# Will this change to a Trainium2 kernel pass its check?

The kernel runs 3 model parts in a row (tinystar, lstm, stablelm) on the 8 cores of one Trainium2 chip. It is written with Tile and Bass and kept as a source tree under src/, which a build step joins into one file. The check builds it, runs it in the instruction-level simulator with the race detector on, and compares the outputs with a reference. The source before the change passes.

## The change

~~~diff
--- a/src/common/order.py
+++ b/src/common/order.py
@@ -1,11 +1,11 @@
 from concourse import mybir
 from src.common.types import BANK_F32, F32, P
+SYNC = mybir.DependencyInfo(mybir.DependencyClass.Sync, mybir.DependencyReason.DATA)
 HAND = {mybir.EngineType.PE, mybir.EngineType.Activation, mybir.EngineType.DVE}
 def by_hand(tc, engines=HAND):
     return tc.manual_schedule(engines=engines)
 def after(tc, later, earlier, why):
-    sync = mybir.DependencyInfo(mybir.DependencyClass.Sync, mybir.DependencyReason.DATA)
-    tc.add_manual_dep(later.ins, earlier.ins.name, sync, reason=why)
+    tc.add_manual_dep(later.ins, earlier.ins.name, SYNC, reason=why)
 def keep_warm(env, bank, count):
     scratch = env.arena.bank(bank, [P, BANK_F32], F32, "warm")
     for _ in range(count):
--- a/src/common/stream.py
+++ b/src/common/stream.py
@@ -1,20 +1,27 @@
-RING = 8
+from src.common.order import SYNC
+RING, DEPTH = 2, 3
 class Stream:
     def __init__(self, env):
-        self.env, self.count = env, 0
+        self.env, self.count, self.gate = env, 0, None
         self.ring = [env.tc.alloc_semaphore(f"stream{i}") for i in range(RING)]
-    def issue(self, loads, limit=None):
-        for n, (tile, parts) in enumerate(loads, 1):
+    def hold(self, inst):
+        self.gate = inst
+    def issue(self, loads):
+        for tile, parts in loads:
+            pieces = [piece for part in parts for piece in cut(*part)]
             sem = self.ring[self.count % RING]
             self.count += 1
-            with self.env.tc.tile_critical(done={(sem, 16 * sum(cuts for _, _, cuts in parts)): [tile]}):
-                for part, source, cuts in parts:
-                    size = part.shape[1] // cuts
-                    for i in range(cuts):
-                        at = slice(i * size, (i + 1) * size)
-                        self.env.nc.sync.dma_start(out=part[:, at], in_=source[:, at]).then_inc(sem, 16)
-            if n == limit:
-                return
+            with self.env.tc.tile_critical(done={(sem, 16 * len(pieces)): [tile]}):
+                if self.gate is not None:
+                    self.env.tc.add_manual_dep(self.env.tc.active_crit_inst, self.gate.ins.name, SYNC, reason="stream hold")
+                    self.gate = None
+                for n, (out, source) in enumerate(pieces):
+                    if n >= DEPTH:
+                        self.env.nc.sync.wait_ge(sem, 16 * (n - DEPTH + 1))
+                    self.env.nc.sync.dma_start(out=out, in_=source).then_inc(sem, 16)
+def cut(part, source, cuts):
+    size = part.shape[1] // cuts
+    return [(part[:, i * size : (i + 1) * size], source[:, i * size : (i + 1) * size]) for i in range(cuts)]
 def blocks(source):
     return source.rearrange("(k p) n -> p k n", p=128)
 
--- a/src/lstm/layer.py
+++ b/src/lstm/layer.py
@@ -34,10 +34,12 @@
         return lambda k: self.trail[:, k, (i - 1) * c.SEQS : i * c.SEQS]
     def open_pair(self, m):
         self.gates = Gates(self.env, self.w, m)
-    def drive(self, m):
-        self.gates.drive(self.x, range(4))
-    def step(self, i):
-        state = advance(self.env, self.gates.recur(i, self.state(i)), self.cell)
+    def drive(self, **which):
+        return self.gates.drive(self.x, **which)
+    def recur(self, i):
+        return self.gates.recur(i, self.state(i))
+    def step(self, i, gates=None):
+        state = advance(self.env, gates or self.recur(i), self.cell)
         self.env.exchange.gather(self.trail[:, :, i * c.SEQS : (i + 1) * c.SEQS], state[:])
     def whole(self, j, banks):
         return WholeBlock(self.env, self.w, j, banks)
--- a/src/lstm/step.py
+++ b/src/lstm/step.py
@@ -8,14 +8,20 @@
         for i, acc in enumerate(self.acc):
             env.nc.tensor.matmul(acc[:], lhsT=w.gates[:], rhs=w.pick[:, 2 * i : 2 * i + 2, :], start=True, stop=True)
     def add(self, out, lhs, rhs):
-        self.env.nc.tensor.matmul(out, lhsT=lhs, rhs=rhs, start=False, stop=True, skip_group_check=True)
-    def drive(self, x, gates):
-        for g in gates:
+        return self.env.nc.tensor.matmul(out, lhsT=lhs, rhs=rhs, start=False, stop=True, skip_group_check=True)
+    def drive(self, x, steps=2, first=0):
+        if steps == 2:
+            runs = [(x[h][:, slot : slot + n], slice(at * c.CHUNK, (at + n) * c.CHUNK)) for h, slot, n, at in c.runs(3 * self.pair, 3)]
+        else:
+            runs = []
+            for at, n in ((0, 64), (64, 32)) if not first else ((96, 32), (128, 64)):
+                (h, slot, _, _), off = c.runs(3 * self.pair + at // c.CHUNK, 1)[0], at % c.CHUNK
+                runs.append((x[h][:, slot : slot + 1, :, off : off + n], slice(at, at + n)))
+        for g in range(4):
             for k in range(c.KB):
-                for half, slot, n, before in c.runs(3 * self.pair, 3):
-                    cols = slice(before * c.CHUNK, (before + n) * c.CHUNK)
-                    src = x[half][:, slot : slot + n, k % c.X_BLOCKS, :]
-                    self.add(self.acc[g // 2][:, g % 2, cols], self.w.w_in[:, k, g, :], src)
+                for src, cols in runs:
+                    last = self.add(self.acc[g // 2][:, g % 2, cols], self.w.w_in[:, k, g, :], src[:, :, k % c.X_BLOCKS, :])
+        return last
     def recur(self, i, state):
         cols = slice((i % 2) * c.SEQS, (i % 2 + 1) * c.SEQS)
         for g in range(4):
--- a/src/schedule.py
+++ b/src/schedule.py
@@ -33,18 +33,21 @@
 def tokens(env, tiny, lstm, stable, ins, homes):
     w, stream = tiny.w, env.stream
     tiny.begin(ins)
-    for loads in (w[0].attention_loads, w[0].up_loads, w[0].down_loads, w[1].attention_loads):
+    stream.issue(w[0].query_loads())
+    stream.hold(tiny.project(0))
+    for loads in (w[0].out_loads, w[0].up_loads, w[0].down_loads, w[1].query_loads, w[1].out_loads):
         stream.issue(loads())
-    tiny.attention(0)
+    tiny.attend(0)
     lstm.begin()
     stable.begin()
     stream.issue(w[1].up_loads())
     tiny.mlp_up(0)
     stream.issue(w[1].down_loads())
     tiny.mlp_down(0)
+    stream.hold(tiny.project(1))
     stream.issue(lstm.w.gate_loads())
     stream.issue(lstm.w.out_loads())
-    tiny.attention(1)
+    tiny.attend(1)
     env.exchange.open(lstm.shared() + stable.shared() + homes, 14)
     stream.issue(stable.w.qkv_loads())
     tiny.mlp_up(1)
@@ -52,19 +55,19 @@
 def steps(env, tiny, lstm, stable, y0, y1, outs):
     nc = env.nc
     keys = stable.keys.turn()
-    def fill(chain, budget):
-        while budget > 0:
-            cost = next(chain, None) if chain else None
+    def run(chain, spare):
+        for cost in chain:
+            if cost is None:
+                break
             if cost == "keys":
-                for _ in keys:
-                    pass
-                continue
-            if cost is None:
-                chain = None
-                cost = next(keys, None)
+                turn(1e9)
+        turn(spare)
+    def turn(spare):
+        while spare > 0:
+            cost = next(keys, None)
             if cost is None:
                 return
-            budget -= cost
+            spare -= cost
     def store_x(x):
         nc.scalar.dma_start(out=outs[1][0:P, :], in_=x[:, 0:1024])
     with by_hand(env.tc):
@@ -75,27 +78,27 @@
         store_tokens(env, y0, outs[0])
         stable.open()
         lstm.open_pair(0)
-        lstm.drive(0)
-        env.nc.scalar.preload_act_table_set("exp_and_others")
-        lstm.step(0)
-        fill(None, GAP + 1.5)
+        first = lstm.recur(0)
+        nc.scalar.preload_act_table_set("exp_and_others")
+        env.stream.hold(lstm.drive(steps=1, first=0))
+        stable.keys.begin()
+        lstm.step(0, first)
+        lstm.drive(steps=1, first=1)
+        turn(2.5)
         lstm.step(1)
         block = lstm.whole(0, (4, 5))
         block.residual(lstm.x)
         chain = stable.chain(block, store_x, lstm.trail, outs[2])
         lstm.open_pair(1)
-        lstm.drive(1)
-        fill(None, 1.5)
+        lstm.drive()
         for i in range(2, lstm_config.STEPS):
             lstm.step(i)
             if i % 2 and i + 1 < lstm_config.STEPS:
                 lstm.open_pair((i + 1) // 2)
-                lstm.drive((i + 1) // 2)
-                fill(chain, GAP - 1.0)
-            else:
-                fill(chain, GAP + 1.0)
-        for _ in range(40):
-            fill(chain, 1.0)
+                lstm.drive()
+            run(chain, 1.8)
+        for _ in range(6):
+            run(chain, 0.0)
     finish_rows(env, lstm, y1, outs[1])
 def finish_rows(env, lstm, y1, out):
     nc, arena = env.nc, env.arena
--- a/src/stablelm/attend.py
+++ b/src/stablelm/attend.py
@@ -5,16 +5,17 @@
 def scores(env, qz, kts):
     nc, arena = env.nc, env.arena
     sc = arena.tile("s.sc", [P, 2, 2, c.SEQS], F32)
+    columns = qz[:].rearrange("p h r b -> p (h r) b")
     for n, bank in enumerate(RAW_BANKS):
-        raw = arena.bank(bank, [P, PER_BANK, 2, 8], F32, "raw")
+        raw = arena.bank(bank, [P, 2, 8, PER_BANK], F32, "raw")
         for i in range(PER_BANK):
             b = n * PER_BANK + i
             for blk in range(2):
                 lhs = kts[b // c.PER][:, b % c.PER, blk, :]
-                nc.tensor.matmul(raw[:, i, blk, :], lhsT=lhs, rhs=qz[:, b].rearrange("p h r -> p (h r)"), start=True, stop=True)
+                nc.tensor.matmul(raw[:, blk, :, i], lhsT=lhs, rhs=columns[:, :, b], start=True, stop=True)
             if i % 16 == 15:
                 yield 1.0
-        picked = raw[:].rearrange("p b k (h r) -> p h k r b", h=c.HEADS)
+        picked = raw[:].rearrange("p k (h r) b -> p h k r b", h=c.HEADS)
         seqs = slice(n * PER_BANK, (n + 1) * PER_BANK)
         for h in range(c.HEADS):
             rows = slice(32 * h, 32 * h + 32)
@@ -54,7 +55,6 @@
     return p, pnew
 def turn_weights(env, p, pz):
     nc = env.nc
-    to = pz[:].rearrange("p b k h r -> p h k r b")
     for k in range(2):
         turned = env.arena.bank(5 - k, [P, 2, P], BF16, "pt")
         for r in range(2):
@@ -62,18 +62,19 @@
         for h in range(c.HEADS):
             rows = slice(32 * h, 32 * h + 32)
             if k:
-                nc.scalar.copy(to[rows, h, k], turned[rows])
+                nc.scalar.copy(pz[rows, k, h], turned[rows])
             else:
-                nc.vector.tensor_copy(to[rows, h, k], turned[rows])
+                nc.vector.tensor_copy(pz[rows, k, h], turned[rows])
 def products(env, vs, pz):
     nc, out = env.nc, []
+    columns = pz[:].rearrange("p k h r b -> p k (h r) b")
     for n in range(2):
-        acc = env.arena.bank(6 + n, [P, 64, c.HEADS, 2], F32, "pv")
+        acc = env.arena.bank(6 + n, [P, 8, 64], F32, "pv")
         for i in range(64):
             b = 64 * n + i
             for blk in range(2):
                 v = vs[b // c.PER][:, b % c.PER, blk * P : (blk + 1) * P]
-                nc.tensor.matmul(acc[:, i], lhsT=v, rhs=pz[:, b, blk].rearrange("p h r -> p (h r)"), start=blk == 0, stop=blk == 1)
+                nc.tensor.matmul(acc[:, :, i], lhsT=v, rhs=columns[:, blk, :, b], start=blk == 0, stop=blk == 1)
             if i % 16 == 15:
                 yield 1.0
         out.append(acc)
@@ -94,7 +95,7 @@
     mix = arena.tile("s.mix", [P, 2, c.SEQS], BF16)
     for n, acc in enumerate(accs):
         seqs = slice(64 * n, 64 * n + 64)
-        by_head = acc[:].rearrange("p b h r -> p h r b")
+        by_head = acc[:].rearrange("p (h r) b -> p h r b", h=c.HEADS)
         nc.scalar.copy(odd[:, :, seqs], by_head[64:128, :, 1])
         nc.vector.tensor_add(half[:, :, seqs], half[:, :, seqs], by_head[0:64, :, 0])
         for par in range(2):
--- a/src/stablelm/layer.py
+++ b/src/stablelm/layer.py
@@ -13,7 +13,7 @@
     def begin(self):
         self.w.biases()
     def open(self):
-        self.qz = self.env.arena.tile("s.qz", [P, c.SEQS, c.HEADS, 2], BF16)
+        self.qz = self.env.arena.tile("s.qz", [P, c.HEADS, 2, c.SEQS], BF16)
         self.env.nc.gpsimd.memset(self.qz[:], 0.0)
     def chain(self, block, store_x, trail, out):
         env, nc, w = self.env, self.env.nc, self.w
@@ -43,7 +43,7 @@
         self.keys.limit = c.PIECES
         yield "keys"
         sc = yield from attend.scores(env, self.qz, self.keys.kt)
-        pz = env.arena.tile("s.pz", [P, c.SEQS, 2, c.HEADS, 2], BF16)
+        pz = env.arena.tile("s.pz", [P, 2, c.HEADS, 2, c.SEQS], BF16)
         nc.gpsimd.memset(pz[:], 0.0)
         self.load_values(vs, values, c.PIECES)
         env.stream.issue(w.out_loads())
--- a/src/stablelm/load.py
+++ b/src/stablelm/load.py
@@ -42,10 +42,11 @@
         load = cache_piece(self.env, self.past, f"s.k{i % c.KEY_RING}", i)
         self.raw[i] = load[0]
         self.env.stream.issue([load])
+    def begin(self):
+        for i in range(c.KEY_RING):
+            self.load(i)
     def turn(self):
         env, nc = self.env, self.env.nc
-        for i in range(c.KEY_RING):
-            self.load(i)
         for i in range(c.PIECES):
             while i >= self.limit:
                 yield None
@@ -55,7 +56,7 @@
                 for b in range(4):
                     for blk in range(2):
                         nc.tensor.transpose(turned[:, b, blk, :], self.raw[i][:, 4 * n + b, blk * P : (blk + 1) * P], env.consts.ident[:])
-                if n % 2:
+                if (i * (c.PER // 4) + n) % 3 == 2:
                     nc.scalar.copy(kt[:, 4 * n : 4 * n + 4], turned[:])
                 else:
                     nc.vector.tensor_copy(kt[:, 4 * n : 4 * n + 4], turned[:])
--- a/src/stablelm/qkv.py
+++ b/src/stablelm/qkv.py
@@ -61,7 +61,6 @@
     return dup
 def turn_queries(env, dup, qz):
     nc = env.nc
-    to = qz[:].rearrange("p b h r -> p r h b")
     for i in range(2):
         turned = env.arena.bank(BANKS[i], [P, 2, P], BF16, "qt")
         for h in range(2):
@@ -70,7 +69,7 @@
         for r in range(2):
             rows = slice(64 * r, 64 * r + 64)
             if i:
-                nc.scalar.copy(to[rows, r, heads], turned[rows])
+                nc.scalar.copy(qz[rows, heads, r], turned[rows])
             else:
-                nc.vector.tensor_copy(to[rows, r, heads], turned[rows])
+                nc.vector.tensor_copy(qz[rows, heads, r], turned[rows])
 
--- a/src/tinystar/config.py
+++ b/src/tinystar/config.py
@@ -12,6 +12,7 @@
 GROUP = 4
 GROUPS = HEADS // GROUP
 MASK_ROW, PEAK_ROW = 64, 96
-COL = dict(g_a=(0, KB, P), b_a=(12, KB, P), b_k=(24, 1, HEAD), b_v=(26, 1, HEAD), g_m=(28, KB, P), b_m=(40, KB, P), b_up=(52, HB, P))
+COL = dict(g_a=(0, KB, P), b_a=(12, KB, P), b_k=(24, 1, HEAD), b_v=(26, 1, HEAD), g_m=(0, KB, P), b_m=(12, KB, P), b_up=(24, HB, P))
+STACKS = ("g_a", "b_a", "b_k", "b_v"), ("g_m", "b_m", "b_up")
 ROW = dict(b_q=0, b_o=32, b_down=64)
 
--- a/src/tinystar/layer.py
+++ b/src/tinystar/layer.py
@@ -30,36 +30,43 @@
     def begin(self, ins):
         env = self.env
         self.x = load_tokens(env, ins["tinystar_x"])
+        env.biases = Biases(env, ins)
         query_rows(env, self.q)
-        env.biases = Biases(env, ins)
-        env.biases.turn()
+        self.masks = triangles(env)
         env.nc.gpsimd.memset(self.v[:, :, c.HEAD :], 1.0)
-        self.masks = triangles(env)
-        key_rows(env, self.kv, self.own)
-    def attention(self, l):
+    def project(self, l):
         env, w, x, q, own, raw = self.env, self.w[l], self.x, self.q, self.own, self.raw[l]
         with by_hand(env.tc):
-            keep_warm(env, 2, 12)
-            env.nc.gpsimd.memset(q[c.PEAK_ROW : c.PEAK_ROW + 1], 0.0)
+            keep_warm(env, 2, 16)
+            if not l:
+                env.biases.turn(0)
             h = norm(env, x, w, "g_a", "b_a")
             keys_values(env, w, h, own)
             env.exchange.gather(raw[:].rearrange("e r two t -> e r (two t)"), own[0 : c.HEAD].rearrange("e two t -> e (two t)"))
             queries(env, w, h, q)
+            env.nc.gpsimd.memset(q[c.PEAK_ROW : c.PEAK_ROW + 1], 0.0)
+            if not l:
+                key_rows(env, self.kv, own)
+                env.biases.turn(1)
             env.nc.scalar.preload_act_table_set("natural_log_exp_and_others")
-            out = env.arena.tile("t.mix", [P, c.KB, P], BF16)
-            att = Attention(env, q, self.kv, own, self.masks, self.v, out)
+            self.mixed = env.arena.tile("t.mix", [P, c.KB, P], BF16)
+            self.att = Attention(env, q, self.kv, own, self.masks, self.v, self.mixed)
             for g in range(c.GROUPS):
-                att.peak_own(g)
-            keep_warm(env, 6, 6)
+                self.att.peak_own(g)
+            keep_warm(env, 6, 10)
             for half in range(2):
-                env.nc.vector.tensor_copy(self.kv[0 : c.HEAD, 0, half], raw[:, :, 0, half * c.CHUNK : (half + 1) * c.CHUNK])
+                there = env.nc.vector.tensor_copy(self.kv[0 : c.HEAD, 0, half], raw[:, :, 0, half * c.CHUNK : (half + 1) * c.CHUNK])
             turn_values(env, raw, own, self.v)
-            att.run()
-            add_product(env, x, lambda b: out[:, b, :], lambda b, cols: w.o[:, b, cols], c.KB, env.biases.row("b_o", l))
+        return there
+    def attend(self, l):
+        env, w = self.env, self.w[l]
+        with by_hand(env.tc):
+            self.att.run()
+            add_product(env, self.x, lambda b: self.mixed[:, b, :], lambda b, cols: w.o[:, b, cols], c.KB, env.biases.row("b_o", l))
     def mlp_up(self, l):
         env, w = self.env, self.w[l]
         with by_hand(env.tc):
-            keep_warm(env, 5, 14)
+            keep_warm(env, 5, 16)
             h = norm(env, self.x, w, "g_m", "b_m")
             env.nc.scalar.preload_act_table_set("gelu_apprx_tanh_and_others")
             self.hid = env.arena.tile("t.hid", [P, c.HB, P], BF16)
--- a/src/tinystar/load.py
+++ b/src/tinystar/load.py
@@ -6,7 +6,7 @@
     raw = arena.tile("t.xin", [P, c.WIDTH], BF16)
     for i in range(2):
         rows = env.ds(env.pid * c.CHUNK + i * c.TOKENS // 2, c.CHUNK)
-        nc.scalar.dma_start(out=raw[i * c.CHUNK : (i + 1) * c.CHUNK, :], in_=x_in[rows, :])
+        nc.sync.dma_start(out=raw[i * c.CHUNK : (i + 1) * c.CHUNK, :], in_=x_in[rows, :])
     x = arena.tile("t.x", [P, c.WIDTH], F32)
     nc.vector.tensor_copy(x[:], raw[:])
     return x
@@ -14,22 +14,28 @@
     def __init__(self, env, ins):
         nc, arena, self.env = env.nc, env.arena, env
         get = lambda name: ins["tinystar_" + name]
-        self.stack = arena.tile("t.stack", [P, P], BF16)
-        nc.gpsimd.memset(self.stack[:], 0.0)
-        for name, (at, n, width) in c.COL.items():
-            rows = get(name).rearrange("l (n p) -> (l n) p", p=width)
-            nc.scalar.dma_start(out=self.stack[at : at + c.LAYERS * n, 0:width], in_=rows)
         self.rows = arena.tile("t.rows", [P, c.LAYERS, c.WIDTH], BF16)
-        for name, at in c.ROW.items():
-            nc.scalar.dma_start(out=self.rows[at : at + 1], in_=get(name).unsqueeze(0))
-        self.cols = arena.tile("t.cols", [P, P], F32)
-    def turn(self):
+        self.stacks, self.cols = [], []
+        for i, names in enumerate(c.STACKS):
+            stack = arena.tile(f"t.stack{i}", [P, P], BF16)
+            nc.gpsimd.memset(stack[:], 0.0)
+            for name in names:
+                at, n, width = c.COL[name]
+                rows = get(name).rearrange("l (n p) -> (l n) p", p=width)
+                nc.scalar.dma_start(out=stack[at : at + c.LAYERS * n, 0:width], in_=rows)
+            self.stacks.append(stack)
+            self.cols.append(arena.tile(f"t.cols{i}", [P, P], F32))
+            for name in ("b_q", "b_o") if i == 0 else ("b_down",):
+                at = c.ROW[name]
+                nc.scalar.dma_start(out=self.rows[at : at + 1], in_=get(name).unsqueeze(0))
+    def turn(self, i):
         turned = self.env.arena.bank(7, [P, P], BF16, "cols")
-        self.env.nc.tensor.transpose(turned[:], self.stack[:], self.env.consts.ident[:])
-        self.env.nc.vector.tensor_copy(self.cols[:], turned[:])
+        self.env.nc.tensor.transpose(turned[:], self.stacks[i][:], self.env.consts.ident[:])
+        self.env.nc.vector.tensor_copy(self.cols[i][:], turned[:])
     def col(self, name, l):
         at, n, width = c.COL[name]
-        return self.cols[0:width, at + l * n : at + (l + 1) * n]
+        cols = next(t for t, names in zip(self.cols, c.STACKS) if name in names)
+        return cols[0:width, at + l * n : at + (l + 1) * n]
     def row(self, name, l):
         at = slice(c.ROW[name], c.ROW[name] + 1)
         return self.rows[at, l], self.env.consts.ones[at]
@@ -37,24 +43,26 @@
     def __init__(self, env, ins, l):
         self.env, self.l = env, l
         self.source = lambda name: ins["tinystar_" + name][l]
-    def attention_loads(self):
+    def query_loads(self):
         arena, w, l = self.env.arena, self.source, self.l
         self.kv = arena.tile(f"t.wkv{l}", [P, 2, c.KB, c.HEAD], BF16)
         yield self.kv, [(self.kv[:, i], blocks(w(name)), 1) for i, name in enumerate(("w_k", "w_v"))]
         self.q = arena.tile(f"t.wq{l}", [P, c.KB, c.WIDTH], BF16)
-        yield self.q, [(self.q[:], blocks(w("w_q")), 6)]
+        yield self.q, [(self.q[:], blocks(w("w_q")), 3)]
+    def out_loads(self):
+        arena, w, l = self.env.arena, self.source, self.l
         self.o = arena.tile(f"t.wo{l}", [P, c.KB, c.WIDTH], BF16)
-        yield self.o, [(self.o[:], blocks(w("w_o")), 6)]
+        yield self.o, [(self.o[:], blocks(w("w_o")), 3)]
     def up_loads(self):
         self.up = []
         for i in range(c.PIECES):
             t = self.env.arena.tile(f"t.wup{self.l}.{i}", [P, c.HIDDEN], BF16)
             self.up.append(t)
-            yield t, [(t[:], self.source("w_up")[i * P : (i + 1) * P, :], 3)]
+            yield t, [(t[:], self.source("w_up")[i * P : (i + 1) * P, :], 2)]
     def down_loads(self):
         self.down, n = [], c.DOWN_BLOCKS * P
         for i in range(c.PIECES):
             t = self.env.arena.tile(f"t.wdown{self.l}.{i}", [P, c.DOWN_BLOCKS, c.WIDTH], BF16)
             self.down.append(t)
-            yield t, [(t[:], blocks(self.source("w_down")[i * n : (i + 1) * n, :]), 4)]
+            yield t, [(t[:], blocks(self.source("w_down")[i * n : (i + 1) * n, :]), 2)]
 
--- a/src/tinystar/plan.py
+++ b/src/tinystar/plan.py
@@ -19,8 +19,10 @@
         Region("t.raw0", 8 * 256 * 2, "begin", "t0.att"),
         Region("t.raw1", 8 * 256 * 2, "begin", "t1.att"),
         Region("t.rows", c.LAYERS * c.WIDTH * 2, "begin", "t1.down"),
-        Region("t.cols", 128 * 4, "begin", "t1.down"),
-        Region("t.stack", 128 * 2, "begin", "begin"),
+        Region("t.cols0", 128 * 4, "begin", "t1.down"),
+        Region("t.cols1", 128 * 4, "begin", "t1.down"),
+        Region("t.stack0", 128 * 2, "begin", "begin"),
+        Region("t.stack1", 128 * 2, "begin", "begin"),
         Region("t.out", c.WIDTH * 2, "hand", "early"),
     ]
     out += [Region(f"t.p{i}", 1024, "begin", "t1.att") for i in range(6)]
~~~

## Review

Which files of the source tree hold the stream, the arena and the regions, the exchange and the schedule?

~~~text
$ wc -l src/*
    1 src/NAME
  206 src/build.py
   56 src/common/arena.py
   27 src/common/consts.py
   12 src/common/env.py
   33 src/common/exchange.py
   36 src/common/norm.py
   12 src/common/order.py
   19 src/common/stream.py
   10 src/common/types.py
   19 src/lstm/config.py
   48 src/lstm/layer.py
   45 src/lstm/load.py
   51 src/lstm/output.py
   25 src/lstm/plan.py
   40 src/lstm/step.py
   11 src/main.py
  122 src/schedule.py
  102 src/stablelm/attend.py
   14 src/stablelm/config.py
   76 src/stablelm/layer.py
   66 src/stablelm/load.py
   38 src/stablelm/plan.py
   75 src/stablelm/qkv.py
  139 src/tinystar/attend.py
   16 src/tinystar/config.py
   74 src/tinystar/layer.py
   59 src/tinystar/load.py
   39 src/tinystar/masks.py
   14 src/tinystar/mlp.py
   38 src/tinystar/plan.py
   38 src/tinystar/project.py
 1561 total
~~~

The listing showed src/common/stream.py, src/common/arena.py, the plan.py files and src/schedule.py. The change shifts the turn of the bias stacks past the start and keeps regions t.stack0 and t.stack1 from "begin" to "begin". How does the arena place regions and switch phases?

~~~text
$ cat -n src/common/arena.py | sed -n '1,56p'
1	import random
2	from dataclasses import dataclass
3	from src.common.types import BANK_BYTES
4	SBUF_BYTES = 182 * 1024
5	ALIGN = 64
6	TRIES = 20000
7	@dataclass(frozen=True)
8	class Region:
9	    name: str
10	    bytes: int
11	    first: str
12	    last: str
13	def first_fit(order):
14	    placed, where = [], {}
15	    for name, size, first, last in order:
16	        offset = 0
17	        for lo, hi in sorted((o, o + s) for o, s, b, e in placed if b <= last and first <= e):
18	            if offset + size <= lo:
19	                break
20	            offset = max(offset, hi)
21	        placed.append((offset, size, first, last))
22	        where[name] = offset
23	    return where, max(o + s for o, s, _, _ in placed)
24	def layout(regions, stages, limit):
25	    at = {s: n for n, s in enumerate(stages)}
26	    order = [(r.name, -(-r.bytes // ALIGN) * ALIGN, at[r.first], at[r.last]) for r in regions]
27	    assert len({r[0] for r in order}) == len(order), "arena: a region is listed twice"
28	    order.sort(key=lambda r: (-r[3], r[2], -r[1]))
29	    where, high = first_fit(order)
30	    rand = random.Random(0)
31	    for _ in range(TRIES):
32	        if high <= limit:
33	            return where
34	        other = order[:]
35	        other.insert(rand.randrange(len(other)), other.pop(rand.randrange(len(other))))
36	        there, top = first_fit(other)
37	        if top <= high:
38	            order, where, high = other, there, top
39	    raise ValueError(f"arena: the plan needs {high} bytes, {limit} are there")
40	class Arena:
41	    def __init__(self, tc, stack, regions, stages):
42	        self.tc, self.nc = tc, tc.nc
43	        self.regions = {r.name: r for r in regions}
44	        self.where = layout(regions, stages, SBUF_BYTES)
45	        self.sbuf = stack.enter_context(tc.sbuf_pool(name="arena", bufs=1))
46	        self.psum = stack.enter_context(tc.psum_pool(name="banks", bufs=1))
47	    def tile(self, name, shape, dtype):
48	        size = dtype_bytes(dtype)
49	        for n in shape[1:]:
50	            size *= n
51	        assert size <= self.regions[name].bytes, f"{name}: {size} bytes asked, {self.regions[name].bytes} planned"
52	        return self.sbuf.tile(list(shape), dtype, name=name.replace(".", "_"), tag=name, offset=self.where[name])
53	    def bank(self, first, shape, dtype, name="acc"):
54	        return self.psum.tile(list(shape), dtype, name=f"{name}_b{first}", tag=f"bank{first}", offset=first * BANK_BYTES)
55	def dtype_bytes(dtype):
56	    return {"bfloat16": 2, "float32": 4, "int32": 4, "uint32": 4}[str(dtype).split(".")[-1]]
~~~

The arena gives two regions distinct bytes where their stages meet, and may give the same bytes where they do not; tiles carry a fixed offset. Line 52 does not show phases or waits for reuse. Which first and last stages do the tinystar regions have?

~~~text
$ cat -n src/tinystar/plan.py | sed -n '1,38p'
1	from src.common.arena import Region
2	from src.tinystar import config as c
3	def regions():
4	    out = [
5	        Region("t.x", c.WIDTH * 4, "begin", "t1.down"),
6	        Region("t.xin", c.WIDTH * 2, "begin", "t0.att"),
7	        Region("t.hat", c.WIDTH * 2, "begin", "t1.up"),
8	        Region("t.h", c.WIDTH * 2, "begin", "t1.up"),
9	        Region("t.q", c.HEADS * 128 * 2, "begin", "t1.att"),
10	        Region("t.own", 2 * 128 * 2, "begin", "t1.att"),
11	        Region("t.v", 10 * 128 * 2, "begin", "t1.att"),
12	        Region("t.mix", c.WIDTH * 2, "begin", "t1.att"),
13	        Region("t.hid", c.HIDDEN * 2, "t0.up", "t1.down"),
14	        Region("t.which", 16 * 64 * 4, "begin", "begin"),
15	        Region("t.inv0", 2048, "begin", "t1.att"),
16	        Region("t.inv1", 2048, "begin", "t1.att"),
17	        Region("t.tri", 2 * 64 * 2, "begin", "t1.att"),
18	        Region("t.kv", 8 * 128 * 2, "begin", "t1.att"),
19	        Region("t.raw0", 8 * 256 * 2, "begin", "t0.att"),
20	        Region("t.raw1", 8 * 256 * 2, "begin", "t1.att"),
21	        Region("t.rows", c.LAYERS * c.WIDTH * 2, "begin", "t1.down"),
22	        Region("t.cols", 128 * 4, "begin", "t1.down"),
23	        Region("t.stack", 128 * 2, "begin", "begin"),
24	        Region("t.out", c.WIDTH * 2, "hand", "early"),
25	    ]
26	    out += [Region(f"t.p{i}", 1024, "begin", "t1.att") for i in range(6)]
27	    att = [("begin", "t0.att"), ("begin", "t1.att")]
28	    up = [("begin", "t0.up"), ("t0.up", "t1.up")]
29	    down = [("begin", "t0.down"), ("t0.down", "t1.down")]
30	    for l in range(c.LAYERS):
31	        out += [
32	            Region(f"t.wq{l}", c.KB * c.WIDTH * 2, *att[l]),
33	            Region(f"t.wkv{l}", c.KB * 2 * c.HEAD * 2, *att[l]),
34	            Region(f"t.wo{l}", c.KB * c.WIDTH * 2, *att[l]),
35	        ]
36	        out += [Region(f"t.wup{l}.{i}", c.HIDDEN * 2, *up[l]) for i in range(c.PIECES)]
37	        out += [Region(f"t.wdown{l}.{i}", c.DOWN_BLOCKS * c.WIDTH * 2, *down[l]) for i in range(c.PIECES)]
38	    return out
~~~

The arena lines above leave open in which order tiles of the same bytes are allocated. How does src/schedule.py order the stages, the tokens and the steps?

~~~text
$ cat -n src/schedule.py | sed -n '1,80p'
1	from contextlib import ExitStack
2	from src.common import consts
3	from src.common.arena import Arena
4	from src.common.env import Env
5	from src.common.exchange import Exchange
6	from src.common.order import by_hand
7	from src.common.stream import Stream
8	from src.common.types import BF16, P
9	from src.lstm import config as lstm_config
10	from src.lstm import plan as lstm_plan
11	from src.lstm.layer import Lstm
12	from src.stablelm import plan as stablelm_plan
13	from src.stablelm.layer import StableLm
14	from src.tinystar import plan as tinystar_plan
15	from src.tinystar.layer import TinyStar
16	STAGES = ["begin", "t0.att", "t0.up", "t0.down", "t1.att", "t1.up", "t1.down", "hand", "early", "scores", "values", "end"]
17	GAP = 3.0
18	def regions():
19	    return consts.regions() + tinystar_plan.regions() + lstm_plan.regions() + stablelm_plan.regions()
20	def run(tc, ins, outs):
21	    with ExitStack() as stack:
22	        env = Env(tc, stack, Arena(tc, stack, regions(), STAGES))
23	        env.consts = consts.Consts(env.arena)
24	        env.stream = Stream(env)
25	        tiny, lstm, stable = TinyStar(env, ins), Lstm(env, ins), StableLm(env, ins)
26	        y0 = tc.nc.dram_tensor("y0_rows", [P, 8, 768], BF16)[:, :, :]
27	        y1 = tc.nc.dram_tensor("y1_parts", [P, 8, 4 * P], BF16)[:, :, :]
28	        env.exchange = Exchange(env)
29	        env.exchange.open(tiny.shared(), 2)
30	        tokens(env, tiny, lstm, stable, ins, [y0, y1])
31	        steps(env, tiny, lstm, stable, y0, y1, outs)
32	        env.exchange.close()
33	def tokens(env, tiny, lstm, stable, ins, homes):
34	    w, stream = tiny.w, env.stream
35	    tiny.begin(ins)
36	    for loads in (w[0].attention_loads, w[0].up_loads, w[0].down_loads, w[1].attention_loads):
37	        stream.issue(loads())
38	    tiny.attention(0)
39	    lstm.begin()
40	    stable.begin()
41	    stream.issue(w[1].up_loads())
42	    tiny.mlp_up(0)
43	    stream.issue(w[1].down_loads())
44	    tiny.mlp_down(0)
45	    stream.issue(lstm.w.gate_loads())
46	    stream.issue(lstm.w.out_loads())
47	    tiny.attention(1)
48	    env.exchange.open(lstm.shared() + stable.shared() + homes, 14)
49	    stream.issue(stable.w.qkv_loads())
50	    tiny.mlp_up(1)
51	    tiny.mlp_down(1)
52	def steps(env, tiny, lstm, stable, y0, y1, outs):
53	    nc = env.nc
54	    keys = stable.keys.turn()
55	    def fill(chain, budget):
56	        while budget > 0:
57	            cost = next(chain, None) if chain else None
58	            if cost == "keys":
59	                for _ in keys:
60	                    pass
61	                continue
62	            if cost is None:
63	                chain = None
64	                cost = next(keys, None)
65	            if cost is None:
66	                return
67	            budget -= cost
68	    def store_x(x):
69	        nc.scalar.dma_start(out=outs[1][0:P, :], in_=x[:, 0:1024])
70	    with by_hand(env.tc):
71	        rows = tiny.result()
72	        lstm.take(rows)
73	        env.exchange.to_first(y0, rows[:])
74	        nc.scalar.dma_start(out=y0[:, 0, :], in_=rows[:])
75	        store_tokens(env, y0, outs[0])
76	        stable.open()
77	        lstm.open_pair(0)
78	        lstm.drive(0)
79	        env.nc.scalar.preload_act_table_set("exp_and_others")
80	        lstm.step(0)
~~~

t.stack is planned from "begin" to "begin", and src/schedule.py lines 36 to 51 write the stream loads of each tinystar part before the compute of that part; neither file shows how a repeated wait on one of two stream semaphores is judged. Hazards named: stream semaphore races, a stream hold that blocks, the two stacks after "begin", bank 7 and q rows, the 2-wide layouts. Where does the library handle critical sections, their done counts and semaphore races?

~~~text
$ grep -rnE 'def tile_critical|active_crit_inst|[Ss]emaphore race|race.{0,30}semaphore|def wait_ge|def alloc_semaphore|def add_manual_dep' lib/concourse
(library or docs, not printed)
~~~

The stubs point to lib/concourse/tile_rust.pyi lines 675, 734 and 849 for manual dependencies, semaphores and critical sections; the semantics of a race on a semaphore were not in those lines. What do the docs say of waits that several DMA increments can reach, and of reuse inside critical sections?

~~~text
$ grep -rnE '[Ss]emaphore.{0,100}(race|partial|in flight|several DMA|same queue|different (DMA|queue|increment))|race.{0,80}(semaphore|wait_ge)|tile_critical|add_manual_dep|partial (count|increment)|intermediate' docs
(library or docs, not printed)
~~~

The search pointed to docs/trainium-docs/engines/05-dma-engines.md line 152, where mixed increments of DMAs in flight together can meet a lower count, and to 02-tile.md lines 118 to 180. The changed stream waits for 16 with up to three DMAs in flight. How does Tile handle counts and successive sections on one listed semaphore?

~~~text
$ cat -n docs/trainium-docs/programming-models/02-tile.md | sed -n '116,182p'
(library or docs, not printed)
~~~

Lines 135 to 174 of 02-tile.md showed that the values in done= count from the section's entry, and that Tile holds back a section's increments on a listed semaphore until the count of the section before is reached, except increments from other cores (line 174). So a ring of two likely serialises and does not race. A wait inside the body is the kernel's own affair. Which loads of src/lstm have more than three pieces?

~~~text
$ grep -rnE 'Region\(|yield [a-z]|yield self|\[\(.*, [0-9]\)|def (gate|out|qkv|cache|load_values|runs|recur)|return load|return acc|X_BLOCKS =|CHUNK =|SEQS|KEY_RING|PER =' src/lstm
src/lstm/step.py:19:    def recur(self, i, state):
src/lstm/step.py:20:        cols = slice((i % 2) * c.SEQS, (i % 2 + 1) * c.SEQS)
src/lstm/step.py:27:    half = env.small([P, 2, c.SEQS], F32, "half")
src/lstm/step.py:28:    new, out, keep, add, twice, bent, gate = (env.small([P, c.SEQS], F32, n) for n in ("new", "out", "keep", "add", "twice", "bent", "gate"))
src/lstm/step.py:37:    state = env.small([P, c.SEQS], BF16, "state")
src/lstm/config.py:2:STEPS, SEQS, HIDDEN = 8, 96, 1024
src/lstm/config.py:3:ROWS = STEPS * SEQS
src/lstm/config.py:4:PAIR = 2 * SEQS
src/lstm/config.py:6:X_BLOCKS = 6
src/lstm/config.py:11:def runs(first, count):
src/lstm/output.py:37:        yield self.w_o, [(self.w_o[:], blocks(ins["lstm_w_o"][:, at]), 1)]
src/lstm/output.py:39:        yield self.row, [(self.row[:], ins["lstm_b_o"][at].rearrange("(n p) -> n p", n=1), 1)]
src/lstm/output.py:42:        yield self.x, [(self.x[:, i], src, 1) for i, src in enumerate(mine)]
src/lstm/output.py:51:        return acc
src/lstm/layer.py:34:        return lambda k: self.trail[:, k, (i - 1) * c.SEQS : i * c.SEQS]
src/lstm/layer.py:41:        self.env.exchange.gather(self.trail[:, :, i * c.SEQS : (i + 1) * c.SEQS], state[:])
src/lstm/plan.py:6:        Region("l.win", c.KB * 512 * 2, "t1.att", "values"),
src/lstm/plan.py:7:        Region("l.wback", c.KB * 512 * 2, "t1.att", "values"),
src/lstm/plan.py:8:        Region("l.wo", c.KB * c.HIDDEN * 2, "t1.att", "end"),
src/lstm/plan.py:9:        Region("l.rows", c.HIDDEN * 2, "begin", "end"),
src/lstm/plan.py:10:        Region("l.gates", 128 * 2, "begin", "values"),
src/lstm/plan.py:11:        Region("l.pick", 4 * c.PAIR * 2, "begin", "values"),
src/lstm/plan.py:12:        Region("l.h0raw", c.HIDDEN * 2, "begin", "begin"),
src/lstm/plan.py:13:        Region("l.h0", c.KB * c.SEQS * 2, "begin", "early"),
src/lstm/plan.py:14:        Region("l.c0raw", 128 * 2, "begin", "begin"),
src/lstm/plan.py:15:        Region("l.cell", c.SEQS * 4, "begin", "end"),
src/lstm/plan.py:16:        Region("l.xown", 2 * c.X_BLOCKS * c.CHUNK * 2, "hand", "hand"),
src/lstm/plan.py:17:        Region("l.x0", x, "t1.up", "end"),
src/lstm/plan.py:18:        Region("l.x1", x, "t1.up", "end"),
src/lstm/plan.py:19:        Region("l.trail", c.KB * c.ROWS * 2, "t1.up", "end"),
src/lstm/plan.py:20:        Region("l.slice", c.SLOTS * 128 * 2, "values", "end"),
src/lstm/plan.py:21:        Region("l.part", 4 * 128 * 2, "values", "end"),
src/lstm/plan.py:22:        Region("l.wos", c.KB * 128 * 2, "values", "end"),
src/lstm/plan.py:23:        Region("l.bos", 128 * 2, "begin", "end"),
src/lstm/plan.py:24:        Region("l.last", c.HIDDEN * 2, "values", "end"),
src/lstm/load.py:7:    def gate_cols(self, gate):
src/lstm/load.py:22:    def gate_loads(self):
src/lstm/load.py:26:            yield t, [(t[:, :, i, :], blocks(self.ins[name][:, self.gate_cols(gate)]), 1) for i, gate in enumerate(c.GATES)]
src/lstm/load.py:27:    def out_loads(self):
src/lstm/load.py:29:        yield self.w_o, [(self.w_o[:], blocks(self.ins["lstm_w_o"]), 8)]
(47 lines in all)
~~~

The ring of two was settled by lines 135 to 157 of 02-tile.md; the pieces per load of StableLM and its ring of keys are still unread. How many pieces does each load of src/stablelm/load.py issue, and when do the key tiles come into being?

~~~text
$ cat -n src/stablelm/load.py | sed -n '1,66p'
1	from src.common.stream import blocks
2	from src.common.types import BF16, F32, P
3	from src.stablelm import config as c
4	class Weights:
5	    def __init__(self, env, ins):
6	        self.env, self.ins = env, ins
7	    def biases(self):
8	        nc, arena, ins = self.env.nc, self.env.arena, self.ins
9	        self.rows = arena.tile("s.rows", [1, 3, c.SHARD], BF16)
10	        for i, n in enumerate("qkv"):
11	            nc.gpsimd.dma_start(out=self.rows[:, i, :], in_=ins[f"stablelm_b_{n}"].rearrange("(n p) -> n p", n=1))
12	        stack = arena.tile("s.stack", [32, P], BF16)
13	        for i, n in enumerate(("g_a", "b_a")):
14	            nc.gpsimd.dma_start(out=stack[16 * i : 16 * i + 16, :], in_=ins["stablelm_" + n].rearrange("(n p) -> n p", p=P))
15	        turned = arena.bank(7, [P, 32], BF16, "cols")
16	        nc.tensor.transpose(turned[:], stack[:], self.env.consts.ident[0:32, 0:32])
17	        self.cols = arena.tile("s.cols", [P, 32], F32)
18	        nc.vector.tensor_copy(self.cols[:], turned[:])
19	        both = self.env.small([1, 2, c.TURN], BF16, "angles")
20	        for i, n in enumerate(("cos", "sin")):
21	            nc.gpsimd.dma_start(out=both[:, i, :], in_=ins["stablelm_" + n])
22	        spread = arena.bank(6, [P, 2, c.TURN], F32, "angles")
23	        nc.tensor.matmul(spread[:], lhsT=self.env.consts.ones[0:1, :], rhs=both[:], start=True, stop=True)
24	        self.turn = arena.tile("s.turn", [P, 2, c.TURN], F32)
25	        nc.vector.tensor_copy(self.turn[:], spread[:])
26	    def qkv_loads(self):
27	        self.qkv = self.env.arena.tile("s.wqkv", [P, c.KB, 3, c.SHARD], BF16)
28	        yield self.qkv, [(self.qkv[:, :, i, :], blocks(self.ins[f"stablelm_w_{n}"]), 4) for i, n in enumerate("qkv")]
29	    def out_loads(self):
30	        self.o = self.env.arena.tile("s.wo", [P, c.KB, c.SHARD], BF16)
31	        yield self.o, [(self.o[:], blocks(self.ins["stablelm_w_o"]), 4)]
32	def cache_piece(env, past, name, i):
33	    tile = env.arena.tile(name, [P, c.PER, 256], BF16)
34	    rows = past[i * c.PER : (i + 1) * c.PER].rearrange("b h s e -> b (h s e)").rearrange("b (p f) -> p b f", p=P)
35	    return tile, [(tile[:], rows, 2)]
36	class Keys:
37	    BANKS = (6, 7)
38	    def __init__(self, env, past):
39	        self.env, self.past, self.kt, self.raw = env, past, [], {}
40	        self.limit = next(n for stage, n in c.KEYS_BY if stage == "early")
41	    def load(self, i):
42	        load = cache_piece(self.env, self.past, f"s.k{i % c.KEY_RING}", i)
43	        self.raw[i] = load[0]
44	        self.env.stream.issue([load])
45	    def turn(self):
46	        env, nc = self.env, self.env.nc
47	        for i in range(c.KEY_RING):
48	            self.load(i)
49	        for i in range(c.PIECES):
50	            while i >= self.limit:
51	                yield None
52	            kt = env.arena.tile(f"s.kt{i}", [P, c.PER, 2, P], BF16)
53	            for n in range(c.PER // 4):
54	                turned = env.arena.bank(self.BANKS[n % 2], [P, 4, 2, P], BF16, "kt")
55	                for b in range(4):
56	                    for blk in range(2):
57	                        nc.tensor.transpose(turned[:, b, blk, :], self.raw[i][:, 4 * n + b, blk * P : (blk + 1) * P], env.consts.ident[:])
58	                if n % 2:
59	                    nc.scalar.copy(kt[:, 4 * n : 4 * n + 4], turned[:])
60	                else:
61	                    nc.vector.tensor_copy(kt[:, 4 * n : 4 * n + 4], turned[:])
62	                if n == c.PER // 4 - 1:
63	                    self.kt.append(kt)
64	                    if i + c.KEY_RING < c.PIECES:
65	                        self.load(i + c.KEY_RING)
66	                yield 0.6
~~~

Loads of more than three pieces do occur: src/stablelm/load.py line 28 gives three parts of four cuts on one semaphore, src/lstm/load.py line 29 gives eight, line 26 one per gate. The changed stream waits for 16 times n-2 between them, with three in flight. Does the race detector reject such a wait that mixed increments can meet?

~~~text
$ grep -rnE '[Rr]ace.detector.{0,200}(semaphore|wait|DMA)|(semaphore|wait|DMA).{0,200}[Rr]ace.detector|two DMAs in flight share one semaphore|[Ss]em(aphore)? ?[Rr]ace|out.of.order.{0,60}(increment|semaphore)' docs
(nothing)
~~~

The last search of the docs printed no line, so the detector's view of mixed increments is still unknown. How does the detector, by the stubs and simulator in lib, treat semaphores and DMAs of one queue in flight together?

~~~text
$ grep -rnE 'RaceDetector|race_detector.*sem|[Ss]emaphore.*\brac(e|es|y)\b|\brac(e|es|y)\b.*([Ss]emaphore|wait)|shar(e|ing) (a|one|the) semaphore|same semaphore' lib/concourse
(library or docs, not printed)
~~~

The search gave the class at lib/concourse/race_detector.pyi line 112, but no line says how it judges mixed increments. The page found earlier, 05-dma-engines.md line 152, describes exactly a lower count with two DMAs in flight. What does that passage say in full?

~~~text
$ cat -n docs/trainium-docs/engines/05-dma-engines.md | sed -n '144,180p'
(library or docs, not printed)
~~~

Lines 147 to 152 of 05-dma-engines.md showed that each DMA engine adds to the semaphore on its own, so 16 can be made up of parts of several DMAs; they did not show the detector's rule. Masks, query rows and exchange code were not opened and remain open. Does the check report the intermediate stream waits?

## Verdict

1. From the fourth piece of a load on, the change adds wait_ge(sem, 16 * (n - DEPTH + 1)) with DEPTH 3 before each DMA, and all pieces of a load are on one ring semaphore. Before, src/common/stream.py had no wait in the body and Tile waited for the whole total, which one set of increments can make.
2. Loads of more than three pieces exist: twelve for s.wqkv (src/stablelm/load.py line 28), eight for l.wo (src/lstm/load.py line 29), four for s.wo. At n = 3 three DMAs are in flight, 48 increments can come, and the wait is for 16. Parts of different DMAs can meet it (05-dma-engines.md lines 147 to 152).
3. Ring of two: closed. Counts start at the section's entry, and this core's increments on a listed semaphore are held back until the previous section's total is there (02-tile.md lines 147, 157 and 174).
4. Bias stacks: both turns precede the loads of stage t0.up in schedule order, so the regions of stage "begin" likely stay safe; the plans of StableLM were not read.
5. Holds: each gate precedes its section in the traced order, and the loads it needs were issued earlier, so a cycle is unlikely.
6. Open: the moved memset of the peak row, key_rows after keys_values, bank 7 in the second turn, and the strided PSUM columns.
7. Step 2 weighs most. That the detector rejects it was not read, but it is likely: a semaphore race.

Forecast: semaphore race.

## The check

~~~text
tile_stack_tinystar_lstm_stablelm.py: 30 modules, 1423 lines
E   concourse.bass_interp.WorkerRaceCondition: Worker process crashed during simulation: 1 (exit code 1), 2 (exit code 1), 3 (exit code 1), 4 (exit code 1), 5 (exit code 1), 6 (exit code 1), 7 (exit code 1), 8 (exit code 1)
E   Worker 1 raised bass_rust.SemaphoreRace: SP (I-11068) waits for semaphore $101 stream0 >= 528, which can be met by SP (I-1355) (incremented it to 528) and also by SP (I-1357) (incremented it to 560): on hardware the wait may pass after either.
E   (The other workers' errors are in this exception's `raised`, and on stderr.)
1 failed
~~~

## Finding the cause

The check answered that the intermediate waits are reported: SemaphoreRace on stream0 for a wait for 528 by SP, met by an increment to 528 and by one to 560. Which lines of src/common/stream.py in its changed form issue the waits and the increments?

~~~text
$ cat -n src/common/stream.py | sed -n '1,27p'
1	from src.common.order import SYNC
2	RING, DEPTH = 2, 3
3	class Stream:
4	    def __init__(self, env):
5	        self.env, self.count, self.gate = env, 0, None
6	        self.ring = [env.tc.alloc_semaphore(f"stream{i}") for i in range(RING)]
7	    def hold(self, inst):
8	        self.gate = inst
9	    def issue(self, loads):
10	        for tile, parts in loads:
11	            pieces = [piece for part in parts for piece in cut(*part)]
12	            sem = self.ring[self.count % RING]
13	            self.count += 1
14	            with self.env.tc.tile_critical(done={(sem, 16 * len(pieces)): [tile]}):
15	                if self.gate is not None:
16	                    self.env.tc.add_manual_dep(self.env.tc.active_crit_inst, self.gate.ins.name, SYNC, reason="stream hold")
17	                    self.gate = None
18	                for n, (out, source) in enumerate(pieces):
19	                    if n >= DEPTH:
20	                        self.env.nc.sync.wait_ge(sem, 16 * (n - DEPTH + 1))
21	                    self.env.nc.sync.dma_start(out=out, in_=source).then_inc(sem, 16)
22	def cut(part, source, cuts):
23	    size = part.shape[1] // cuts
24	    return [(part[:, i * size : (i + 1) * size], source[:, i * size : (i + 1) * size]) for i in range(cuts)]
25	def blocks(source):
26	    return source.rearrange("(k p) n -> p k n", p=128)
~~~

The other workers' messages are not yet known. Do the lines of check.log that name a race all name a stream semaphore and the SP engine?

~~~text
$ grep -rnE 'SemaphoreRace|RaceCondition|uninitialized|conflicting|stream\.py' check.log
1:WARNING: tile_critical section (traced at src/common/stream.py:14) still waits and drains, because done= leaves out l_x0_1647, l_x1_1648
31:bass_rust.SemaphoreRace: SP (I-11068) waits for semaphore $101 stream0 >= 528, which can be met by SP (I-1355) (incremented it to 528) and also by SP (I-1357) (incremented it to 560): on hardware the wait may pass after either.
45:bass_rust.SemaphoreRace: SP (I-11068) waits for semaphore $101 stream0 >= 528, which can be met by SP (I-1355) (incremented it to 528) and also by SP (I-1357) (incremented it to 560): on hardware the wait may pass after either.
59:bass_rust.SemaphoreRace: SP (I-11068) waits for semaphore $101 stream0 >= 528, which can be met by SP (I-1355) (incremented it to 528) and also by SP (I-1357) (incremented it to 560): on hardware the wait may pass after either.
73:bass_rust.SemaphoreRace: SP (I-11068) waits for semaphore $101 stream0 >= 528, which can be met by SP (I-1355) (incremented it to 528) and also by SP (I-1357) (incremented it to 560): on hardware the wait may pass after either.
87:bass_rust.SemaphoreRace: SP (I-11068) waits for semaphore $101 stream0 >= 528, which can be met by SP (I-1355) (incremented it to 528) and also by SP (I-1357) (incremented it to 560): on hardware the wait may pass after either.
101:bass_rust.SemaphoreRace: SP (I-11068) waits for semaphore $101 stream0 >= 528, which can be met by SP (I-1355) (incremented it to 528) and also by SP (I-1357) (incremented it to 560): on hardware the wait may pass after either.
115:bass_rust.SemaphoreRace: SP (I-11068) waits for semaphore $101 stream0 >= 528, which can be met by SP (I-1355) (incremented it to 528) and also by SP (I-1357) (incremented it to 560): on hardware the wait may pass after either.
129:bass_rust.SemaphoreRace: SP (I-11068) waits for semaphore $101 stream0 >= 528, which can be met by SP (I-1355) (incremented it to 528) and also by SP (I-1357) (incremented it to 560): on hardware the wait may pass after either.
143:E   concourse.bass_interp.WorkerRaceCondition: Worker process crashed during simulation: 1 (exit code 1), 2 (exit code 1), 3 (exit code 1), 4 (exit code 1), 5 (exit code 1), 6 (exit code 1), 7 (exit code 1), 8 (exit code 1)
144:E   Worker 1 raised bass_rust.SemaphoreRace: SP (I-11068) waits for semaphore $101 stream0 >= 528, which can be met by SP (I-1355) (incremented it to 528) and also by SP (I-1357) (incremented it to 560): on hardware the wait may pass after either.
147:WARNING  concourse:_compat.py:1116 tile_critical section (traced at src/common/stream.py:14) still waits and drains, because done= leaves out l_x0_1647, l_x1_1648
~~~

The 9 matching SemaphoreRace lines of check.log name stream0 and SP with the same instructions; line 20 of src/common/stream.py is the wait and line 21 the increment. A warning is also there: a section of line 14 still waits and drains, because done= leaves out l_x0 and l_x1. Does one semaphore per slot in flight cure the race?

The message names SP waiting for stream0 >= 528, met by the increment of I-1355 to 528 and by that of I-1357 to 560. In src/common/stream.py line 21 adds 16 per piece to the one semaphore of the load, and line 20, new in the change, waits for 16 * (n - DEPTH + 1). Between 528 and 560 lie two more increments of 16, so the piece waited for and the two after it are in flight together, which is DEPTH = 3. Their partial increments can add up to 528 before the first piece has landed. The old code had no wait between the pieces: done= listed the total of a load, and the next section's increments on that semaphore were held back until that total was complete (02-tile.md line 157). Line 20 with the shared semaphore of line 12 set the race off.

~~~diff
--- a/src/common/stream.py
+++ b/src/common/stream.py
@@ -3,21 +3,22 @@
 class Stream:
     def __init__(self, env):
         self.env, self.count, self.gate = env, 0, None
-        self.ring = [env.tc.alloc_semaphore(f"stream{i}") for i in range(RING)]
+        self.ring = [[env.tc.alloc_semaphore(f"stream{i}_{j}") for j in range(DEPTH)] for i in range(RING)]
     def hold(self, inst):
         self.gate = inst
     def issue(self, loads):
         for tile, parts in loads:
             pieces = [piece for part in parts for piece in cut(*part)]
-            sem = self.ring[self.count % RING]
+            sems = self.ring[self.count % RING][: len(pieces)]
             self.count += 1
-            with self.env.tc.tile_critical(done={(sem, 16 * len(pieces)): [tile]}):
+            with self.env.tc.tile_critical(done={(sem, 16 * len(pieces[j::DEPTH])): [tile] for j, sem in enumerate(sems)}):
                 if self.gate is not None:
                     self.env.tc.add_manual_dep(self.env.tc.active_crit_inst, self.gate.ins.name, SYNC, reason="stream hold")
                     self.gate = None
                 for n, (out, source) in enumerate(pieces):
+                    sem = sems[n % DEPTH]
                     if n >= DEPTH:
-                        self.env.nc.sync.wait_ge(sem, 16 * (n - DEPTH + 1))
+                        self.env.nc.sync.wait_ge(sem, 16 * (n // DEPTH))
                     self.env.nc.sync.dma_start(out=out, in_=source).then_inc(sem, 16)
 def cut(part, source, cuts):
     size = part.shape[1] // cuts
~~~

The SemaphoreRace on the stream is likely gone, because each semaphore then has one piece in flight and each wait in the body covers all increments issued on it. The kernel likely passes; the masks, the banks and the PSUM columns of the change have not been read and could still fail.

~~~text
tile_stack_tinystar_lstm_stablelm.py: 30 modules, 1424 lines
Relative error of output 0 in the simulator: 4.519e-03
Relative error of output 1 in the simulator: 4.793e-03
Relative error of output 2 in the simulator: 5.906e-03
1 passed
~~~

The fix was run again with one part left out at a time (lines of the changed kernel):
- src/common/stream.py:6: needed; without it: E   TypeError: 'bass_rust.SemaphoreHandle' object is not subscriptable
- src/common/stream.py:12: needed; without it: E   NameError: name 'sems' is not defined
- src/common/stream.py:14: needed; without it: E   UnboundLocalError: cannot access local variable 'sem' where it is not associated with a value
- src/common/stream.py:19: needed; without it: E   NameError: name 'sem' is not defined
- src/common/stream.py:20: needed; without it: E   concourse.bass_interp.DeadlockException: Deadlock detected!

## Why

In src/common/stream.py the change adds, from the fourth piece of a load on, a wait by SP for 16 * (n - DEPTH + 1) with DEPTH 3, while all pieces of the load share one semaphore. Two later pieces have then been issued on it. The check raised SemaphoreRace: the wait for stream0 >= 528 could be met by I-1355 and also by I-1357. With DEPTH semaphores per ring entry and a wait for 16 * (n // DEPTH) on the slot's own one, the check passed; that patch changed semaphores and counts together.

To carry away: waits between pieces failed where later pieces had already been issued on the same semaphore, while loads without such waits, and waits that covered each increment issued so far in the load on their slot's semaphore, held.

Read before the verdict: src/common/arena.py:1-56, src/tinystar/plan.py:1-38, src/schedule.py:1-80, docs/trainium-docs/programming-models/02-tile.md:116-182, src/stablelm/load.py:1-66, docs/trainium-docs/engines/05-dma-engines.md:144-180.
